# Will this change to a Trainium2 kernel pass its check?

The kernel runs 3 model parts in a row (bitnet, griffin, tinyllama) on the 8 cores of one Trainium2 chip. It is written with Tile and Bass and kept as a source tree under src/, which a build step joins into one file. The check builds it, runs it in the instruction-level simulator with the race detector on, and compares the outputs with a reference. The source before the change passes.

## The change

~~~diff
--- a/src/bitnet/attend.py
+++ b/src/bitnet/attend.py
@@ -58,12 +58,12 @@
         to = parts(ar.sb("b_mix"), g)
         for j in range(2):
             q, mask = ar.sb("b_qT")[:, j, span(g)], (a, ar.sb("tri")[:n, :n])
-            out.append(Unit(k, len(out), q, ar.sb("b_kT")[:, 0, : a + n], ar.sb("b_v")[:, :, 0, :], mask, to[j]))
+            out.append(Unit(k, len(out), q, ar.sb("b_kT")[:, 0, : a + n], ar.sb("b_kv")[:, :, 1, 0, :], mask, to[j]))
         at = 0 if n == P else P
         q, mask = ar.sb("b_qx")[:, halves(g)], (a, ar.sb("b_maskx")[: n // 2, at : at + n])
-        out.append(Unit(k, len(out), q, ar.sb("b_kT")[:, 1, : a + n], ar.sb("b_v")[:, :, 1, :], mask, to[2]))
+        out.append(Unit(k, len(out), q, ar.sb("b_kT")[:, 1, : a + n], ar.sb("b_kv")[:, :, 1, 1, :], mask, to[2]))
     return out
-def run(k, weave):
+def run(k, before):
     us = units(k)
     def mix(i):
         us[i].mix()
@@ -72,6 +72,7 @@
             k.marks["mix"] = k.ex.gather(mix_landing(k, g), whole(k, "b_mix", g))
     def score(i):
         us[i].score()
-        weave.fill()
+        if i % 3 == 2 and i < 8:
+            before[i // 3 + 1]()
     in_steps([score, lambda i: us[i].soft(), lambda i: us[i].turn(), mix], len(us))
 
--- a/src/bitnet/blocks.py
+++ b/src/bitnet/blocks.py
@@ -1,5 +1,5 @@
 from concourse import bass
-from src.bitnet.config import FF_BLOCKS, FF_TAIL, TOKENS
+from src.bitnet.config import FF_BLOCKS, FF_TAIL, KV_OWN, TOKENS
 from src.common.dims import CORES
 def size(g):
     return TOKENS[g][1]
@@ -18,6 +18,9 @@
     return k.ar.sb(name)[:, part(g)]
 def parts(own, g):
     return [own[:, part(g)][:, s] for s in inner(size(g))]
+def kv_landing(k, g):
+    name, at = (("ex_a", 7680), ("ex_b", 6400), ("ex_b", 7680))[g]
+    return k.ex.view(name, 2 * KV_OWN, at, rows=size(g))
 def mix_landing(k, g):
     return k.ex.view("ex_a", 5 * size(g) // 2, 3 * CORES * TOKENS[g][0])
 def x2_landing(k, g):
--- a/src/bitnet/config.py
+++ b/src/bitnet/config.py
@@ -1,5 +1,6 @@
 T, D = 320, 2560
 CHUNKS = D // 128
+RUN = 4
 HEAD = 128
 TOKENS = ((0, 128), (128, 128), (256, 64))
 HALF_T = T // 2
--- a/src/bitnet/load.py
+++ b/src/bitnet/load.py
@@ -1,10 +1,12 @@
 from concourse import bass
-from src.bitnet.config import FF_BLOCKS, FF_OWN, HALF_T, KV_OWN, T
+from src.bitnet.config import CHUNKS, FF_BLOCKS, FF_OWN, HALF_T, KV_OWN, RUN, T
 from src.common.dims import CORES, P, blocks
 def chunks(w, cols):
     return w[:, cols].rearrange("(k p) n -> p k n", p=P)
-def by_partition(w, cols):
-    return w.rearrange("(p k) n -> p k n", p=P)[:, :, cols]
+def in_runs(w, cols):
+    return w.rearrange("(a p b) n -> p a b n", p=P, b=RUN)[:, :, :, cols]
+def by_run(t):
+    return t.rearrange("p (a b) n -> p a b n", b=RUN)
 def own(k):
     return bass.ds(k.core(k.nc.sync).id * 256, 256)
 def extra(k):
@@ -21,8 +23,10 @@
     x, half, m = k.ins["bitnet_x"][:, extra(k)], k.core(k.nc.sync).half, HALF_T // 5
     both = x[:256].rearrange("(g p) n -> p g n", g=2)[bass.ds(half * 2 * m, 2 * m)]
     return [(t[:, :2, :], both), (t[:m, 2, :], x[256:T][bass.ds(half * m, m)])]
-def square(name, cols, rows=chunks):
-    return lambda k, t: [(t[:], rows(k.ins[name], cols(k)))]
+def square(name, cols):
+    return lambda k, t: [(t[:], chunks(k.ins[name], cols(k)))]
+def first(name, cols):
+    return lambda k, t: [(by_run(t[:])[:, a], in_runs(k.ins[name], cols(k))[:, a]) for a in range(CHUNKS // RUN)]
 def up(part):
     def pieces(k, t):
         out = []
@@ -42,8 +46,8 @@
     return pieces
 LOADS = {
     "b_x0": x_rows(0), "b_x1": x_rows(1), "b_x2r": x_rows(2), "b_rope": rope,
-    "b_wkv": lambda k, t: [(t[:, s], by_partition(k.ins[f"bitnet_w_{n}"], slice(0, KV_OWN))) for s, n in enumerate("kv")],
-    "b_wq": square("bitnet_w_q", own, by_partition), "b_wqx": square("bitnet_w_q", extra, by_partition),
+    "b_wkv": lambda k, t: [(by_run(t[:, s]), in_runs(k.ins[f"bitnet_w_{n}"], slice(0, KV_OWN))) for s, n in enumerate("kv")],
+    "b_wq": first("bitnet_w_q", own), "b_wqx": first("bitnet_w_q", extra),
     "b_xown": lambda k, t: [(t[:], k.ins["bitnet_x"][:256, own(k)].rearrange("(b p) n -> p b n", p=P))],
     "b_xownb": lambda k, t: [(t[:], k.ins["bitnet_x"][256:T, own(k)])], "b_xext": x_extra,
     "b_wo": square("bitnet_w_o", own), "b_wox": square("bitnet_w_o", extra),
@@ -51,7 +55,8 @@
     "b_wd": down(own, False), "b_wdt": down(own, True), "b_wdx": down(extra, False), "b_wdtx": down(extra, True),
 }
 def gains_in(k):
-    k.stream.issue(k.ar.sb("b_ga"), [(k.ar.sb("b_ga")[:], k.ins["bitnet_g_a"].rearrange("(p k) -> p k", p=P))], "small")
+    t, g = k.ar.sb("b_ga"), k.ins["bitnet_g_a"].rearrange("(a p b) -> p a b", p=P, b=RUN)
+    k.stream.issue(t, [(t[:].rearrange("p (a b) -> p a b", b=RUN), g)], "small")
 def gains(k):
     gm, core = k.ins["bitnet_g_m"].rearrange("(k p) -> k p", p=P), k.core(k.nc.sync)
     k.cols.add("b_gm", gm[bass.ds(core.id * 2, 2), :])
@@ -60,5 +65,4 @@
 def clear(k):
     nc, ar = k.nc, k.ar
     nc.gpsimd.memset(ar.sb("b_rope")[64:, :, 2, :], 0.0)
-    nc.gpsimd.memset(ar.sb("b_kvrow")[64:, :, 2, :], 0.0)
 
--- a/src/bitnet/norm_in.py
+++ b/src/bitnet/norm_in.py
@@ -1,18 +1,21 @@
 from src.bitnet.blocks import inner, size, whole
-from src.bitnet.config import CHUNKS, D, EPS, SCALE, T, TOKENS
+from src.bitnet.config import CHUNKS, D, EPS, RUN, SCALE, T, TOKENS
 from src.common.dims import ACT, ALU, BF, P, blocks
 from src.common.matmul import Turns
 from src.common.norms import columns_to_rows, rsqrt_mean
 from src.common.pipeline import Pipeline, scale_rows
 def x_rows(k, b):
     return k.ar.sb(("b_x0", "b_x1", "b_x2r")[b])
+def columns(c):
+    a, b = divmod(c, RUN)
+    return slice(P * RUN * a + b, P * RUN * (a + 1), RUN)
 def turn_x(k):
     nc, ar = k.nc, k.ar
     xT, ident, gain = ar.sb("b_xT"), ar.sb("ident"), ar.sb("b_ga32")
     nc.vector.tensor_copy(gain[:], ar.sb("b_ga")[:])
     def work(c, ps):
         for b, (a, m) in enumerate(blocks(T)):
-            last = nc.tensor.matmul(ps[:, a : a + m], x_rows(k, b)[:, c::CHUNKS], ident[:m, :m], start=True, stop=True)
+            last = nc.tensor.matmul(ps[:, a : a + m], x_rows(k, b)[:, columns(c)], ident[:m, :m], start=True, stop=True)
         return last
     def leave(engine, c, ps):
         return scale_rows(nc, engine, xT[:, c, :], ps[:], gain[:, c : c + 1], ACT.Copy)
--- a/src/bitnet/plan.py
+++ b/src/bitnet/plan.py
@@ -10,12 +10,12 @@
     Item("b_wkv", (P, 2, CHUNKS, KV_OWN), BF, LOAD, B_KV),
     Item("b_ga", (P, CHUNKS), BF, LOAD, B_IN),
     Item("b_ga32", (P, CHUNKS), F32, LOAD, B_IN),
-    Item("b_kvrow", (P, 2, 3, KV_OWN), BF, LOAD, B_Q),
-    Item("b_kall", (P, 3, 640), BF, B_Q, B_Q),
-    Item("b_vall", (P, 3, 640), BF, B_Q, B_Q),
-    Item("b_xown", (P, 2, 256), BF, LOAD, B_Q),
-    Item("b_xownb", (64, 256), BF, LOAD, B_Q),
-    Item("b_xext", (64, 3, P), BF, LOAD, B_Q),
+    Item("b_kvrow", (P, 3, 2, KV_OWN), BF, B_KV, B_Q),
+    Item("b_kvall", (P, 3, 2, 640), BF, B_Q, B_Q),
+    Item("b_kv", (P, 3, 2, 2, P), BF, B_Q, B_ATTN),
+    Item("b_xown", (P, 2, 256), BF, LOAD, B_ATTN),
+    Item("b_xownb", (64, 256), BF, LOAD, B_ATTN),
+    Item("b_xext", (64, 3, P), BF, LOAD, B_ATTN),
     Item("b_xT", (P, CHUNKS, T), BF, B_IN, B_ATTN),
     Item("b_xres", (P, OWN), F32, B_IN, B_OUT),
     Item("b_stat", (P, 16), F32, LOAD, B_DOWN),
@@ -23,7 +23,7 @@
     Item("b_rstd", (P, T), F32, B_IN, B_Q),
     Item("b_cosq", (P, T), F32, B_IN, B_ATTN),
     Item("b_sinq", (P, T), F32, B_IN, B_ATTN),
-    Item("b_turn", (P, T), F32, B_Q, B_ATTN, 4),
+    Item("b_turn", (P, T), BF, B_Q, B_ATTN, 6),
     Item("b_wq", (P, CHUNKS, 256), BF, LOAD, B_Q),
     Item("b_wqx", (P, CHUNKS, P), BF, LOAD, B_ATTN),
     Item("b_wo", (P, CHUNKS, 256), BF, LOAD, B_OUT),
@@ -36,13 +36,10 @@
     Item("b_wdx", (P, CORES, FF_BLOCKS, P), BF, B_OUT, B_DOWN),
     Item("b_wdt", (FF_TAIL, CORES, 256), BF, B_Q, B_DOWN),
     Item("b_wdtx", (FF_TAIL, CORES, P), BF, B_OUT, B_DOWN),
-    Item("b_krow", (P, 3, 2, P), BF, B_Q, B_Q),
     Item("b_krot", (P, 3, 2, P), BF, B_Q, B_Q),
-    Item("b_ktmp", (P, 4, 3, 2, 64), BF, B_Q, B_Q),
+    Item("b_ktmp", (P, 3, 4, 2, 64), BF, B_Q, B_Q),
     Item("b_kT", (P, 2, T), BF, B_Q, B_ATTN),
-    Item("b_v", (P, 3, 2, P), BF, B_Q, B_ATTN),
-    Item("b_qT", (P, 3, T), BF, B_Q, B_ATTN),
-    Item("b_q2", (P, T), F32, B_ATTN, B_ATTN),
+    Item("b_qT", (P, 2, T), BF, B_Q, B_ATTN),
     Item("b_qx", (P, HALF_T), BF, B_Q, B_ATTN),
     Item("b_masks", (64, 2, 192), BF, LOAD, B_IN),
     Item("b_maskx", (64, 192), BF, LOAD, B_ATTN),
@@ -68,6 +65,6 @@
 BANKS = {
     "b_x": (0, 1, 2, 3), "b_stat": (4,), "b_tables": (5, 6), "b_kv": (6, 5, 0), "b_q": (6, 7, 5),
     "b_s": (0, 1), "b_turn": (2, 3), "b_mix": (4,),
-    "b_out": (6, 7, 5), "b_up": (0, 1, 2, 3), "b_tail": (5,), "b_down": (6, 7, 4), "b_rows": (4, 5),
+    "b_out": (6, 7, 5), "b_up": (0, 1, 2, 3, 6, 7), "b_tail": (5,), "b_down": (6, 7, 4), "b_rows": (4, 5),
 }
 
--- a/src/bitnet/qkv.py
+++ b/src/bitnet/qkv.py
@@ -1,69 +1,54 @@
 from concourse import bass
-from src.bitnet.blocks import halves, mine, size, span
+from src.bitnet.blocks import halves, kv_landing, mine, size, span
 from src.bitnet.config import CHUNKS, KV_OWN, T, TOKENS
-from src.common.dims import ALU, BF, P, blocks
+from src.common.dims import ALU, BF, P
 from src.common.matmul import Sum, accumulate
-def kv(k):
-    nc, ar = k.nc, k.ar
-    w, own = ar.sb("b_wkv"), ar.sb("b_kvrow")
-    for b, (a, m) in enumerate(blocks(T)):
-        ps = ar.bank("b_kv", b, (P, 2 * KV_OWN), k.f32)
-        accumulate(nc, ps[:m].rearrange("p (s n) -> p s n", s=2), [(ar.sb("b_xT")[:, c, a : a + m], w[:, :, c]) for c in range(CHUNKS)])
-        src = ps[:m].rearrange("p (s n) -> p s n", s=2)
-        nc.vector.tensor_scalar(own[:m, :, b, :], src, ar.sb("b_stat")[:m, 3 + b : 4 + b], None, ALU.mult)
-    for s in range(2):
-        k.marks["kv"] = k.ex.gather(landing(k, s), own[:, s].rearrange("p b n -> p (b n)"))
-def landing(k, s):
-    return k.ex.view("ex_b", 3 * KV_OWN, s * 8 * 3 * KV_OWN)
-def pick(k):
-    nc, ar = k.nc, k.ar
-    for s, (row, name, engine) in enumerate((("b_kall", "b_krow", nc.vector), ("b_vall", "b_v", nc.scalar))):
-        every, t = ar.sb(row), ar.sb(name)
-        copy = nc.scalar.copy if s else nc.vector.tensor_copy
-        got = landing(k, s).rearrange("p r (b n) -> p b r n", b=3)
-        for b in range(3):
-            copy(every[:, b].rearrange("p (r n) -> p r n", r=8), got[:, b])
-        copy(t[:, :, 0, :], every[:, :, bass.ds(k.core(engine).pair * P, P)])
-        copy(t[:, :, 1, :], every[:, :, 512:640])
-def turn_keys(k):
-    nc, ar = k.nc, k.ar
-    row, out, tmp = (ar.sb(n) for n in ("b_krow", "b_krot", "b_ktmp"))
-    lo, hi = row[:, :, :, :64], row[:, :, :, 64:]
-    cos, sin = (ar.sb("b_rope")[:, i].unsqueeze(2).broadcast_to([P, 3, 2, 64]) for i in range(2))
-    nc.vector.tensor_tensor(tmp[:, 0], hi, sin, ALU.mult)
-    nc.vector.tensor_tensor(tmp[:, 1], lo, cos, ALU.mult)
-    nc.vector.tensor_tensor(out[:, :, :, :64], tmp[:, 1], tmp[:, 0], ALU.subtract)
-    nc.vector.tensor_tensor(tmp[:, 2], lo, sin, ALU.mult)
-    nc.vector.tensor_tensor(tmp[:, 3], hi, cos, ALU.mult)
-    nc.vector.tensor_tensor(out[:, :, :, 64:], tmp[:, 3], tmp[:, 2], ALU.add)
-    for g in range(2):
-        ps = ar.bank("b_turn", g, (P, T), BF)
-        for b, (a, m) in enumerate(blocks(T)):
-            nc.tensor.transpose(ps[:, a : a + m], out[:m, b, g, :], ar.sb("ident")[:m, :m])
-        nc.scalar.copy(ar.sb("b_kT")[:, g, :], ps[:])
-def rotate(k, engine, out, q, cos, sin):
-    a, b = k.ar.next("b_turn"), k.ar.next("b_turn")
-    engine.tensor_tensor(a[:], q[:], cos[:], ALU.mult)
-    engine.tensor_tensor(b[:64], q[64:], sin[64:], ALU.mult)
-    engine.tensor_tensor(b[64:], q[:64], sin[:64], ALU.mult)
-    engine.tensor_tensor(out, a[:], b[:], ALU.add)
+def kv(k, g):
+    nc, ar, n = k.nc, k.ar, size(g)
+    ps, own = ar.bank("b_kv", g, (P, 2, KV_OWN), k.f32), ar.sb("b_kvrow")[:n, g]
+    accumulate(nc, ps[:n], [(ar.sb("b_xT")[:, c, span(g)], ar.sb("b_wkv")[:, :, c]) for c in range(CHUNKS)])
+    nc.vector.tensor_scalar(own, ps[:n], ar.sb("b_stat")[:n, 3 + g : 4 + g], None, ALU.mult)
+    k.marks["kv"] = k.ex.gather(kv_landing(k, g), own.rearrange("p s n -> p (s n)"))
+def pick(k, g):
+    nc, ar, n = k.nc, k.ar, size(g)
+    copy, mult, add = nc.vector.tensor_copy, ALU.mult, ALU.add
+    every, own = ar.sb("b_kvall")[:n, g], ar.sb("b_kv")[:n, g]
+    copy(every.rearrange("p s (r n) -> p s r n", r=8), kv_landing(k, g).rearrange("p r (s n) -> p s r n", s=2))
+    copy(own[:, :, 0, :], every[:, :, bass.ds(k.core(nc.vector).pair * P, P)])
+    copy(own[:, :, 1, :], every[:, :, 512:640])
+    row, out, tmp = own[:, 0], ar.sb("b_krot")[:n, g], ar.sb("b_ktmp")[:n, g]
+    lo, hi = row[:, :, :64], row[:, :, 64:]
+    cos, sin = (ar.sb("b_rope")[:n, i, g].unsqueeze(1).broadcast_to([n, 2, 64]) for i in range(2))
+    tt = nc.vector.tensor_tensor
+    tt(tmp[:, 0], hi, sin, mult)
+    tt(tmp[:, 1], lo, cos, mult)
+    tt(out[:, :, :64], tmp[:, 1], tmp[:, 0], ALU.subtract)
+    tt(tmp[:, 2], lo, sin, mult)
+    tt(tmp[:, 3], hi, cos, mult)
+    tt(out[:, :, 64:], tmp[:, 3], tmp[:, 2], add)
+def turn_keys(k, g):
+    nc, ar, n = k.nc, k.ar, size(g)
+    ps = ar.bank("b_turn", g, (P, 2, n), BF)
+    for i in range(2):
+        nc.tensor.transpose(ps[:, i, :], ar.sb("b_krot")[:n, g, i, :], ar.sb("ident")[:n, :n])
+    nc.scalar.copy(ar.sb("b_kT")[:, :, span(g)], ps[:])
 def queries(k, j):
     nc, ar = k.nc, k.ar
     ps = ar.bank("b_q", j, (P, T), k.f32)
-    s = Sum(nc, ps[:], CHUNKS)
     w = ar.sb("b_wqx") if j == 2 else ar.sb("b_wq")[:, :, j * P : j * P + P]
-    def piece(c):
-        def go():
-            s.add([(w[:, i, :], ar.sb("b_xT")[:, i, :]) for i in range(c, c + 4)])
-        return go
-    def leave():
-        out = ar.sb("b_qT")[:, j, :]
+    parts = [ar.next("b_turn") for _ in range(2)]
+    def sums():
+        accumulate(nc, ps[:], [(w[:, c, :], ar.sb("b_xT")[:, c, :]) for c in range(CHUNKS)])
+    def products():
+        for t, table in zip(parts, ("b_cosq", "b_sinq")):
+            nc.vector.tensor_tensor(t[:], ps[:], ar.sb(table)[:], ALU.mult)
+    def rotated():
+        out = ar.bank("b_q", j, (P, T), k.f32)
+        accumulate(nc, out[:], [(ar.sb("ident")[:], parts[0][:]), (ar.sb("swap")[:], parts[1][:])])
         if j < 2:
-            rotate(k, nc.vector, out, ps, ar.sb("b_cosq"), ar.sb("b_sinq"))
+            nc.scalar.copy(ar.sb("b_qT")[:, j, :], out[:])
             return
-        nc.scalar.copy(ar.sb("b_q2")[:], ps[:])
-        rotate(k, nc.gpsimd, out, ar.sb("b_q2"), ar.sb("b_cosq"), ar.sb("b_sinq"))
         for g in range(len(TOKENS)):
-            nc.gpsimd.tensor_copy(ar.sb("b_qx")[:, halves(g)], out[:, span(g)][:, mine(k, size(g), nc.gpsimd)])
-    return [piece(c) for c in range(0, CHUNKS, 4)] + [leave]
+            nc.scalar.copy(ar.sb("b_qx")[:, halves(g)], out[:, span(g)][:, mine(k, size(g), nc.scalar)])
+    return sums, products, rotated
 
--- a/src/common/consts.py
+++ b/src/common/consts.py
@@ -1,18 +1,19 @@
 from src.common.arena import Item
 from src.common.dims import ALU, BF, F32, P
-from src.common.stages import B_ATTN, LOAD
+from src.common.stages import B_ATTN, B_UP, LOAD
 MASKED = -(2.0**100)
 BANKS = {"warm0": (0,), "warm4": (4,), "warm7": (7,)}
 def items(last):
     return [
         Item("ident", (P, P), BF, 0, last),
         Item("ident32", (P, P), F32, 0, last),
+        Item("swap", (P, P), BF, 0, B_ATTN),
         Item("ones", (P, 512), BF, 0, last),
         Item("ones32", (P, P), F32, 0, last),
         Item("tri", (P, P), BF, 0, last),
         Item("expo", (P, 4), F32, 0, last),
         Item("rows1", (P, P), BF, LOAD, B_ATTN),
-        Item("rows", (P, P), BF, LOAD, B_ATTN),
+        Item("rows", (P, P), BF, LOAD, B_UP),
         Item("cols", (P, P), F32, 0, last),
     ]
 def warm(nc, ar, bank, n, width=512, ps=None):
@@ -26,6 +27,8 @@
     nc.gpsimd.memset(ar.sb("expo")[:], -0.5)
     nc.gpsimd.affine_select(ar.sb("ident32")[:], ar.sb("ones32")[:], [[-1, P]], ALU.is_equal, 0.0, base=0, channel_multiplier=1)
     nc.vector.tensor_copy(ar.sb("ident")[:], ar.sb("ident32")[:])
+    for h in range(2):
+        nc.vector.tensor_copy(ar.sb("swap")[:, 64 * h : 64 * h + 64], ar.sb("ident32")[:, 64 - 64 * h : 128 - 64 * h])
     nc.gpsimd.memset(ar.sb("tri")[:], 0.0)
     nc.gpsimd.affine_select(ar.sb("tri")[:], ar.sb("tri")[:], [[-1, P]], ALU.is_ge, MASKED, base=0, channel_multiplier=1)
 class Columns:
--- a/src/griffin/plan.py
+++ b/src/griffin/plan.py
@@ -11,15 +11,15 @@
     Item("g_wg", (P, CHUNKS, FF_OWN), BF, B_DOWN, G_UP),
     Item("g_wm", (P, CHUNKS, FF_OWN), BF, B_DOWN, G_UP),
     Item("g_wd", (P, FF_BLOCKS, D), BF, B_DOWN, G_DOWN),
-    Item("g_col", (P, 32), F32, B_DOWN, G_DOWN),
+    Item("g_col", (P, 32), F32, B_UP, G_DOWN),
     Item("g_xg", (P, OWN), BF, B_UP, G_PROJ),
     Item("g_sq", (P, OWN), BF, B_UP, G_OUT),
     Item("g_part", (1, 2 * T), F32, B_UP, G_UP),
     Item("g_rstd", (P, T), F32, B_DOWN, G_PROJ),
     Item("g_rstd0", (P, TH), F32, G_UP, G_UP),
     Item("g_rstd1", (P, TH), F32, G_UP, G_UP),
-    Item("g_diag", (P, TAPS, 2, P), BF, B_DOWN, G_PROJ),
-    Item("g_pad", (P, 2, T + TAPS - 1), BF, B_DOWN, G_PROJ),
+    Item("g_diag", (P, TAPS, 2, P), BF, B_UP, G_PROJ),
+    Item("g_pad", (P, 2, T + TAPS - 1), BF, B_UP, G_PROJ),
     Item("g_tmp", (P, TH), F32, B_DOWN, G_UP, 8),
     Item("g_side", (P, 2, T), F32, B_DOWN, G_GATE),
     Item("g_u", (P, 2, T), F32, B_DOWN, G_GATE),
--- a/src/schedule.py
+++ b/src/schedule.py
@@ -1,7 +1,6 @@
 from src.bitnet import attend, down, load, norm_in, out, qkv, up
 from src.common import consts
 from src.common.dims import ACT
-from src.common.weave import Weave
 from src.griffin import down as g_down
 from src.griffin import enter, gates, proj, rates
 from src.griffin import load as g_load
@@ -15,17 +14,16 @@
 from src.tinyllama import qkv as t_qkv
 def start(k):
     nc, stream = k.nc, k.stream
-    for engine in (nc.vector, nc.scalar):
-        k.read_index(engine)
+    load.gains_in(k)
+    stream.run("b_rope", queue="small")
     nc.scalar.preload_act_table(ACT.Exp)
+    k.read_index(nc.vector)
     consts.make(nc, k.ar)
     load.clear(k)
-    load.gains_in(k)
     stream.run("b_x0", "b_x1", "b_x2r", "b_wkv")
-    stream.run("b_rope", queue="small")
     k.read_index(nc.sync, nc.gpsimd)
-    consts.warm(nc, k.ar, "warm7", 30)
-    stream.run("b_wq", "b_wqx", "b_wo", "b_xown", "b_xownb", "b_xext")
+    consts.warm(nc, k.ar, "warm7", 20)
+    stream.run("b_wqx", "b_wq", "b_wo", "b_xown", "b_xownb", "b_xext")
     load.gains(k)
     stream.run("b_wox")
     attend.masks(k)
@@ -40,44 +38,47 @@
     tables.rotation(k)
     tables.masks(k)
     tables.zero_queries(k)
+def first_projections(k):
+    for g in range(3):
+        qkv.kv(k, g)
+    k.stream.run("b_wgu0", "b_wgu1", "b_wgu2", after="kv")
+    later_columns(k)
+    k.read_index(k.nc.scalar)
+    norm_in.rope_tables(k)
+    heads = [qkv.queries(k, j) for j in (2, 0, 1)]
+    for i, (sums, products, _) in enumerate(heads):
+        sums()
+        products()
+        if i:
+            heads[i - 1][2]()
+        qkv.pick(k, i)
+    for g in range(2):
+        qkv.turn_keys(k, g)
+    heads[2][2]()
 def bitnet(k):
     start(k)
     norm_in.stats(k)
     norm_in.turn_x(k)
     norm_in.rstd(k)
-    qkv.kv(k)
-    k.stream.run("b_wgu0", "b_wgu1", "b_wgu2", after="kv")
-    later_columns(k)
-    norm_in.rope_tables(k)
-    weave = Weave()
-    weave.add(qkv.queries(k, 0))
-    *second, rotate_second = qkv.queries(k, 1)
-    weave.add(second)
-    weave.rest()
-    rotate_second()
-    weave.add(qkv.queries(k, 2))
-    weave.rest()
-    qkv.pick(k)
-    qkv.turn_keys(k)
+    first_projections(k)
+    attend.run(k, {1: lambda: None, 2: lambda: qkv.turn_keys(k, 2)})
     norm_in.residual(k)
     k.cols.turn("rows1", "b_s")
-    attend.run(k, weave)
-    k.cols.turn("rows", "b_s")
     k.stream.fine = True
     k.nc.gpsimd.memset(k.ar.sb("b_wgut")[:], 0.0)
     for part in range(2):
         up.pack_tails(k, part)
-    consts.warm(k.nc, k.ar, "warm7", 6)
     out.run(k)
     k.stream.run("b_wd", "b_wdt", "b_wdx", "b_wdtx", after="x2_1")
     up.pack_tails(k, 2)
     up.group(k, 0, lambda: out.squares(k, 2))
+    k.cols.turn("rows", "b_s")
+    tables_of_all(k)
     up.group(k, 1)
     k.stream.run("g_wu", "g_wy", "g_wr", "g_wi", after="hid_1")
     down.group(k, 0, lambda: enter.ready(k, 0))
     enter.squares(k, 0)
     up.group(k, 2)
-    tables_of_all(k)
     down.group(k, 1, lambda: enter.ready(k, 1))
     enter.squares(k, 1)
     k.stream.run("g_wo", after="y0_1")
--- a/src/tinyllama/plan.py
+++ b/src/tinyllama/plan.py
@@ -1,6 +1,6 @@
 from src.common.arena import Item
 from src.common.dims import BF, CORES, F32, P
-from src.common.stages import G_DOWN, G_UP, B_DOWN, T_ATTN, T_OUT, T_QKV
+from src.common.stages import G_DOWN, G_UP, B_UP, T_ATTN, T_OUT, T_QKV
 from src.tinyllama.config import B, CHUNKS, D, E, G, KEYS, NB, PAIRS, QUADS, ROWS, S, SC
 ITEMS = [
     Item("t_k", (P, NB, SC * E), BF, G_UP, G_DOWN),
@@ -10,11 +10,11 @@
     Item("t_wk", (P, CHUNKS, 2 * E), BF, G_UP, T_QKV),
     Item("t_wk1", (P, CHUNKS, E), BF, G_UP, T_QKV),
     Item("t_wv", (P, CHUNKS, E), BF, G_UP, T_QKV),
-    Item("t_rot", (P, 2, E), BF, B_DOWN, T_QKV),
-    Item("t_rot32", (P, 3, 2, E), F32, B_DOWN, B_DOWN),
-    Item("t_maskn", (P, 2, NB), BF, B_DOWN, T_ATTN),
-    Item("t_mask4", (P, 4), F32, B_DOWN, T_ATTN),
-    Item("t_mask16", (P, 16), F32, B_DOWN, B_DOWN),
+    Item("t_rot", (P, 2, E), BF, B_UP, T_QKV),
+    Item("t_rot32", (P, 3, 2, E), F32, B_UP, B_UP),
+    Item("t_maskn", (P, 2, NB), BF, B_UP, T_ATTN),
+    Item("t_mask4", (P, 4), F32, B_UP, T_ATTN),
+    Item("t_mask16", (P, 16), F32, B_UP, B_UP),
     Item("t_xg", (P, 2, B), BF, G_DOWN, T_QKV),
     Item("t_sq", (P, 2 * B), BF, G_DOWN, T_QKV),
     Item("t_part", (1, B), F32, G_DOWN, T_QKV),
@@ -24,7 +24,7 @@
     Item("t_rstd", (P, NB), F32, T_QKV, T_QKV),
     Item("t_qb", (P, 4, NB), BF, T_QKV, T_QKV),
     Item("t_kb", (P, NB), BF, T_QKV, T_QKV),
-    Item("t_qs", (P, QUADS, 2, 32), BF, B_DOWN, T_ATTN),
+    Item("t_qs", (P, QUADS, 2, 32), BF, B_UP, T_ATTN),
     Item("t_knew", (P, NB), BF, T_QKV, T_ATTN),
     Item("t_vnew", (NB, E), BF, T_QKV, T_ATTN),
     Item("t_p", (P, 2, KEYS), BF, T_ATTN, T_ATTN),
~~~

## Review

Nothing has been printed yet beyond the change itself, which moves tile lifetimes, exchange landings, PSUM banks and engine order. This call is to find out how the arena places tiles, how banks are allotted, and what happens when lifetimes end.

~~~text
$ cat -n src/common/arena.py | sed -n '1,80p'
1	from dataclasses import dataclass
2	from src.common.dims import row_bytes
3	SBUF_BYTES = 206 * 1024
4	BANK_BYTES = 2048
5	BANKS = 8
6	ALIGN = 64
7	@dataclass(frozen=True)
8	class Item:
9	    name: str
10	    shape: tuple
11	    dtype: object
12	    first: int
13	    last: int
14	    copies: int = 1
15	    def one(self):
16	        return -(-row_bytes(self.shape, self.dtype) // ALIGN) * ALIGN
17	    def bytes(self):
18	        return self.one() * self.copies
19	def pack(items):
20	    placed, offsets = [], {}
21	    for it in sorted(items, key=lambda i: (-i.bytes(), i.first, i.name)):
22	        live = sorted((o, o + n) for o, n, a, b in placed if a <= it.last and it.first <= b)
23	        at = 0
24	        for lo, hi in live:
25	            if lo - at >= it.bytes():
26	                break
27	            at = max(at, hi)
28	        assert at + it.bytes() <= SBUF_BYTES, f"arena: no room for {it.name} at {at}, {it.bytes()} bytes"
29	        assert it.name not in offsets, f"arena: {it.name} is listed twice"
30	        offsets[it.name] = at
31	        placed.append((at, it.bytes(), it.first, it.last))
32	    return offsets
33	class Arena:
34	    def __init__(self, tc, stack, items, banks):
35	        self.items = {it.name: it for it in items}
36	        self.offsets = pack(items)
37	        self.pool = stack.enter_context(tc.sbuf_pool(name="arena", bufs=1))
38	        self.banks = stack.enter_context(tc.psum_pool(name="banks", bufs=1))
39	        self.plan = banks
40	        self.tiles, self.turn, self.made = {}, {}, 0
41	    def _tile(self, it, copy):
42	        self.made += 1
43	        tag = f"{it.name}_{self.made}"
44	        return self.pool.tile(list(it.shape), it.dtype, name=tag, tag=tag, offset=self.offsets[it.name] + copy * it.one())
45	    def sb(self, name):
46	        if name not in self.tiles:
47	            self.tiles[name] = self._tile(self.items[name], 0)
48	        return self.tiles[name]
49	    def next(self, name):
50	        it = self.items[name]
51	        n = self.turn.get(name, 0)
52	        self.turn[name] = n + 1
53	        return self._tile(it, n % it.copies)
54	    def bank(self, name, i, shape, dtype):
55	        k = self.plan[name][i % len(self.plan[name])]
56	        assert k * BANK_BYTES + row_bytes(shape, dtype) <= BANKS * BANK_BYTES, shape
57	        self.made += 1
58	        tag = f"bank{k}_{self.made}"
59	        return self.banks.tile(list(shape), dtype, name=tag, tag=tag, offset=k * BANK_BYTES)
~~~

arena.py shows that pack places by size and stage interval, and that a tile is made at first use (line 46); bank makes a new tile per request. This call is to find out the whole list of bitnet tiles with their lifetimes and shapes in the plan before the change.

~~~text
$ cat -n src/bitnet/plan.py | sed -n '1,75p'
1	from src.bitnet.config import CHUNKS, D, FF_BLOCKS, FF_OWN, FF_TAIL, HALF_T, KV_OWN, OWN, T, TOKENS
2	from src.common.arena import Item
3	from src.common.dims import BF, CORES, F32, P
4	from src.common.stages import B_ATTN, B_DOWN, B_IN, B_KV, B_OUT, B_Q, B_UP, G_OUT, LOAD, T_OUT
5	ITEMS = [
6	    Item("b_x0", (P, D), BF, LOAD, B_IN),
7	    Item("b_x1", (P, D), BF, LOAD, B_IN),
8	    Item("b_x2r", (64, D), BF, LOAD, B_IN),
9	    Item("b_junk", (P, 3, D), BF, B_IN, B_IN),
10	    Item("b_wkv", (P, 2, CHUNKS, KV_OWN), BF, LOAD, B_KV),
11	    Item("b_ga", (P, CHUNKS), BF, LOAD, B_IN),
12	    Item("b_ga32", (P, CHUNKS), F32, LOAD, B_IN),
13	    Item("b_kvrow", (P, 2, 3, KV_OWN), BF, LOAD, B_Q),
14	    Item("b_kall", (P, 3, 640), BF, B_Q, B_Q),
15	    Item("b_vall", (P, 3, 640), BF, B_Q, B_Q),
16	    Item("b_xown", (P, 2, 256), BF, LOAD, B_Q),
17	    Item("b_xownb", (64, 256), BF, LOAD, B_Q),
18	    Item("b_xext", (64, 3, P), BF, LOAD, B_Q),
19	    Item("b_xT", (P, CHUNKS, T), BF, B_IN, B_ATTN),
20	    Item("b_xres", (P, OWN), F32, B_IN, B_OUT),
21	    Item("b_stat", (P, 16), F32, LOAD, B_DOWN),
22	    Item("b_rope", (P, 2, 3, 64), BF, LOAD, B_Q),
23	    Item("b_rstd", (P, T), F32, B_IN, B_Q),
24	    Item("b_cosq", (P, T), F32, B_IN, B_ATTN),
25	    Item("b_sinq", (P, T), F32, B_IN, B_ATTN),
26	    Item("b_turn", (P, T), F32, B_Q, B_ATTN, 4),
27	    Item("b_wq", (P, CHUNKS, 256), BF, LOAD, B_Q),
28	    Item("b_wqx", (P, CHUNKS, P), BF, LOAD, B_ATTN),
29	    Item("b_wo", (P, CHUNKS, 256), BF, LOAD, B_OUT),
30	    Item("b_wox", (P, CHUNKS, P), BF, LOAD, B_OUT),
31	    Item("b_wgu0", (P, 8, 2 * FF_OWN), BF, LOAD, B_UP),
32	    Item("b_wgu1", (P, 8, 2 * FF_OWN), BF, LOAD, B_UP),
33	    Item("b_wgu2", (P, 4, 2 * FF_OWN), BF, LOAD, B_UP),
34	    Item("b_wgut", (P, CHUNKS, P), BF, B_ATTN, B_UP),
35	    Item("b_wd", (P, CORES, FF_BLOCKS, 256), BF, B_Q, B_DOWN),
36	    Item("b_wdx", (P, CORES, FF_BLOCKS, P), BF, B_OUT, B_DOWN),
37	    Item("b_wdt", (FF_TAIL, CORES, 256), BF, B_Q, B_DOWN),
38	    Item("b_wdtx", (FF_TAIL, CORES, P), BF, B_OUT, B_DOWN),
39	    Item("b_krow", (P, 3, 2, P), BF, B_Q, B_Q),
40	    Item("b_krot", (P, 3, 2, P), BF, B_Q, B_Q),
41	    Item("b_ktmp", (P, 4, 3, 2, 64), BF, B_Q, B_Q),
42	    Item("b_kT", (P, 2, T), BF, B_Q, B_ATTN),
43	    Item("b_v", (P, 3, 2, P), BF, B_Q, B_ATTN),
44	    Item("b_qT", (P, 3, T), BF, B_Q, B_ATTN),
45	    Item("b_q2", (P, T), F32, B_ATTN, B_ATTN),
46	    Item("b_qx", (P, HALF_T), BF, B_Q, B_ATTN),
47	    Item("b_masks", (64, 2, 192), BF, LOAD, B_IN),
48	    Item("b_maskx", (64, 192), BF, LOAD, B_ATTN),
49	    Item("b_p", (P, T), BF, B_ATTN, B_ATTN, 6),
50	    Item("b_pT", (P, 3, P), BF, B_ATTN, B_ATTN, 3),
51	    Item("b_soft", (P, 4), F32, B_ATTN, B_ATTN, 6),
52	    Item("b_mix", (P, OWN), BF, B_ATTN, B_OUT),
53	    Item("b_mixh", (P, CHUNKS, HALF_T), BF, B_OUT, B_OUT),
54	    Item("b_hidh", (P, FF_BLOCKS, CORES, HALF_T), BF, B_UP, B_DOWN),
55	    Item("b_hidth", (FF_TAIL, CORES, HALF_T), BF, B_UP, B_DOWN),
56	    Item("b_x2", (P, OWN), F32, B_OUT, B_DOWN),
57	    Item("b_x2g", (P, OWN), BF, B_OUT, B_UP),
58	    Item("b_sq", (P, OWN), BF, B_OUT, B_UP),
59	    Item("b_part", (1, T), F32, B_OUT, B_UP),
60	    *(Item(f"b_rstd2_{g}", (P, n), F32, B_UP, B_UP) for g, (_, n) in enumerate(TOKENS)),
61	    Item("b_act", (P, 3, P), F32, B_UP, B_UP, 3),
62	    *(Item(f"b_hid{g}", (P, FF_BLOCKS * n), BF, B_UP, B_DOWN) for g, (_, n) in enumerate(TOKENS)),
63	    *(Item(f"b_hidt{g}", (FF_TAIL, n), BF, B_UP, B_DOWN) for g, (_, n) in enumerate(TOKENS)),
64	    Item("b_y", (P, OWN), BF, B_UP, G_OUT),
65	    Item("b_yrow", (P, 3, 256), BF, B_DOWN, T_OUT),
66	    Item("b_yrowx", (64, 3, P), BF, B_DOWN, T_OUT),
67	]
68	BANKS = {
69	    "b_x": (0, 1, 2, 3), "b_stat": (4,), "b_tables": (5, 6), "b_kv": (6, 5, 0), "b_q": (6, 7, 5),
70	    "b_s": (0, 1), "b_turn": (2, 3), "b_mix": (4,),
71	    "b_out": (6, 7, 5), "b_up": (0, 1, 2, 3), "b_tail": (5,), "b_down": (6, 7, 4), "b_rows": (4, 5),
72	}
~~~

The plan held b_v, b_q2 and b_krow, which the change removes. Hazards: pool overlaps, exchange landings, banks 6 and 7 in b_up, the later scalar index, rotary signs. Question: which lines define and use the exchange, marks, index and stream?

~~~text
$ grep -rnE 'k\.ex\b|\.marks|read_index|class |ex_a|ex_b|def gather|b_v\b|b_q2|b_kvrow|b_turn' src
src/griffin/gates.py:12:    sums(k, f"g_gates{h}", blocks, landed(k.ex.view("ex_b", OWN, 4096), h), leave)
src/griffin/gates.py:37:        k.marks[f"g_{h}"] = k.ex.gather(k.ex.view("ex_a", OWN)[:, :, slot(h)], mine)
src/griffin/down.py:6:    return k.ex.view("ex_a", OWN_H, 4096 + h * CORES * OWN_H)
src/griffin/down.py:16:    k.marks[f"y1_{h}"] = k.ex.scatter(landing(k, h), mine[:])
src/griffin/proj.py:45:    k.marks[f"u_{h}"] = k.ex.gather(k.ex.view("ex_b", OWN, 4096)[:, :, slot(h)], mine)
src/griffin/enter.py:6:    return k.ex.view("ex_b", OWN_H, h * CORES * OWN_H)
src/griffin/enter.py:12:    k.marks[f"y0_{h}"] = k.ex.gather(landing(k, h), mine)
src/griffin/enter.py:18:    k.ex.stack(ar.sb("ex_p1")[:, tokens(h)], part)
src/griffin/up.py:9:    acts = landed(k.ex.view("ex_b", OWN), h)
src/griffin/out.py:16:            k.marks[f"x2b_{h}"] = k.ex.gather(k.ex.view("ex_b", OWN)[:, :, slot(h)], mine)
src/griffin/out.py:19:    sums(k, f"g_out{h}", blocks, landed(k.ex.view("ex_a", OWN), h), leave)
src/griffin/out.py:22:    k.ex.stack(ar.sb("ex_p0")[:, tokens(h)], part)
src/schedule.py:19:        k.read_index(engine)
src/schedule.py:26:    k.read_index(nc.sync, nc.gpsimd)
src/common/rank0.py:11:class RowSink:
src/common/rank0.py:15:        k.ex.claim(self.rows[:, :])
src/common/rank0.py:17:        self.sem = self.k.ex.free.pop(0)
src/common/rank0.py:18:        tc, cc = self.k.tc, self.k.ex.cc
src/common/rank0.py:30:            k.ex.cc.wait_inc(self.sem, total, acquire=[self.rows[:, :]])
src/common/rank0.py:33:                wait_for(k.tc, copy, k.marks[after], "the exchange goes first")
src/common/kit.py:7:class Core:
src/common/kit.py:14:class Kit:
src/common/kit.py:22:        self.marks = {}
src/common/kit.py:25:    def read_index(self, *engines):
src/common/arena.py:8:class Item:
src/common/arena.py:33:class Arena:
src/common/stream.py:15:class Stream:
src/common/stream.py:31:            wait_for(tc, section, self.k.marks[after], "the exchange goes first")
src/common/weave.py:1:class Weave:
src/common/consts.py:31:class Columns:
src/common/matmul.py:2:class Sum:
src/common/matmul.py:13:class Turns:
src/common/exchange.py:5:BUFFERS = {"ex_a": (P, 9216, BF), "ex_b": (P, 9216, BF), "ex_t": (48, 2560, BF), "ex_p0": (CORES, 320, F32), "ex_p1": (CORES, 512, F32)}
src/common/exchange.py:7:class Exchange:
src/common/exchange.py:26:    def gather(self, every, mine):
src/common/pipeline.py:2:class Pipeline:
src/common/pipeline.py:28:class Chain:
src/tinyllama/enter.py:12:        k.marks["y1"] = k.ex.gather(k.ex.view("ex_b", 2 * B), ar.sb("t_xg")[:].rearrange("p j b -> p (j b)"))
src/tinyllama/enter.py:15:        k.ex.stack(ar.sb("ex_p1")[:, :B], ar.sb("t_part")[:])
src/tinyllama/enter.py:19:    every = k.ex.view("ex_b", 2 * B).rearrange("p r (j b) -> p (r j) b", j=2)
(73 lines in all)
~~~

The grep pointed to exchange.py line 5: ex_a and ex_b each hold 9216 columns. This call is to find out how view, claim, gather and stack pick a region, a semaphore and a wait, and whether the new landings fit.

~~~text
$ cat -n src/common/exchange.py | sed -n '1,80p'
1	from src.common.arena import Item
2	from src.common.dims import BF, CORES, F32, GROUPS, P
3	from src.common.stages import LAST, LOAD
4	SENDS = 40
5	BUFFERS = {"ex_a": (P, 9216, BF), "ex_b": (P, 9216, BF), "ex_t": (48, 2560, BF), "ex_p0": (CORES, 320, F32), "ex_p1": (CORES, 512, F32)}
6	ITEMS = [Item(n, (p, c), t, LOAD, LAST) for n, (p, c, t) in BUFFERS.items()]
7	class Exchange:
8	    def __init__(self, tc, stack, arena):
9	        self.tc, self.scope, self.ar = tc, stack, arena
10	        self.bufs = [arena.sb(n)[:] for n in BUFFERS]
11	    def claim(self, buf):
12	        self.bufs.append(buf)
13	    def open(self):
14	        self.cc = self.scope.enter_context(self.tc.collective(replica_groups=GROUPS, shared_outs=self.bufs, sems=SENDS))
15	        self.free = list(self.cc.sems)
16	    def view(self, name, width, at=0, rows=None):
17	        buf = self.ar.sb(name)
18	        n = buf.shape[0] if rows is None else rows
19	        return buf[:n, at : at + CORES * width].rearrange("p (r f) -> p r f", r=CORES)
20	    def _send(self, every, mine, **pattern):
21	        sem = self.free.pop(0)
22	        inc = self.cc.remote_dma_broadcast_einops(every, mine, remote_sem=sem, **pattern)
23	        sent = self.cc.last_trigger
24	        self.cc.wait_inc(sem, inc, acquire=[every])
25	        return sent
26	    def gather(self, every, mine):
27	        return self._send(every, mine, repeat="R p f -> S p R f")
28	    def scatter(self, every, mine):
29	        return self._send(every, mine, rearrange="R p S f -> S p R f")
30	    def stack(self, every, mine):
31	        return self._send(every, mine, repeat="R p f -> S (R p) f")
~~~

This call is to find out what the landing helpers of blocks.py for mix, x2 and hid occupy in ex_a and ex_b, next to the new kv_landing.

~~~text
$ cat -n src/bitnet/blocks.py | sed -n '1,60p'
1	from concourse import bass
2	from src.bitnet.config import FF_BLOCKS, FF_TAIL, TOKENS
3	from src.common.dims import CORES
4	def size(g):
5	    return TOKENS[g][1]
6	def span(g):
7	    a, n = TOKENS[g]
8	    return slice(a, a + n)
9	def halves(g):
10	    a, n = TOKENS[g]
11	    return slice(a // 2, (a + n) // 2)
12	def part(g):
13	    a, n = TOKENS[g]
14	    return slice(5 * a // 2, 5 * (a + n) // 2)
15	def inner(n):
16	    return slice(0, n), slice(n, 2 * n), slice(2 * n, 5 * n // 2)
17	def whole(k, name, g):
18	    return k.ar.sb(name)[:, part(g)]
19	def parts(own, g):
20	    return [own[:, part(g)][:, s] for s in inner(size(g))]
21	def mix_landing(k, g):
22	    return k.ex.view("ex_a", 5 * size(g) // 2, 3 * CORES * TOKENS[g][0])
23	def x2_landing(k, g):
24	    return k.ex.view("ex_b", 5 * size(g) // 2, CORES * part(g).start) if g < 2 else k.ex.view("ex_a", 5 * size(g) // 2, 7680)
25	def hid_landing(k, g):
26	    return k.ex.view("ex_a", FF_BLOCKS * size(g), FF_BLOCKS * CORES * TOKENS[g][0])
27	def tail_landing(k, g):
28	    return k.ex.view("ex_t", size(g), CORES * TOKENS[g][0], rows=FF_TAIL)
29	def moving(every, g):
30	    s = inner(size(g))
31	    full = [(2 * r + j, every[:, r, s[j]]) for j in range(2) for r in range(CORES)]
32	    return full + [(16 + q, every[:, q::4, s[2]]) for q in range(4)]
33	def mine(k, n, engine=None):
34	    return bass.ds(k.core(engine or k.nc.vector).half * (n // 2), n // 2)
35	def half_moving(k, every, g, t):
36	    n, copy = size(g), k.nc.vector.tensor_copy
37	    s = inner(n)
38	    for j in range(2):
39	        copy(t[:, j:16:2, :], every[:, :, s[j]][:, :, mine(k, n)])
40	    extra = every.rearrange("p (h q) f -> p h q f", h=2)[:, bass.ds(k.core(k.nc.vector).half, 1), :, s[2]]
41	    copy(t[:, 16:, :], extra.squeeze(1))
42	    return [(c, t[:, c, :]) for cs in (range(0, 16, 2), range(1, 16, 2), range(16, 20)) for c in cs]
~~~

The landings of ex_a at 7680 also serve x2 group 2. Hazard: rope load before the sync index. Question: does load.py read a core index in rope, and which loads use queue small?

~~~text
$ cat -n src/bitnet/load.py | sed -n '1,70p'
1	from concourse import bass
2	from src.bitnet.config import FF_BLOCKS, FF_OWN, HALF_T, KV_OWN, T
3	from src.common.dims import CORES, P, blocks
4	def chunks(w, cols):
5	    return w[:, cols].rearrange("(k p) n -> p k n", p=P)
6	def by_partition(w, cols):
7	    return w.rearrange("(p k) n -> p k n", p=P)[:, :, cols]
8	def own(k):
9	    return bass.ds(k.core(k.nc.sync).id * 256, 256)
10	def extra(k):
11	    return bass.ds(k.core(k.nc.sync).quad * P + 2048, P)
12	def x_rows(b):
13	    a, m = blocks(T)[b]
14	    return lambda k, t: [(t[:], k.ins["bitnet_x"][a : a + m, :])]
15	def rope(k, t):
16	    pieces = []
17	    for i, name in enumerate(("bitnet_cos", "bitnet_sin")):
18	        pieces += [(t[:, i, :2, :], k.ins[name][:256].rearrange("(b p) n -> p b n", p=P)), (t[:64, i, 2, :], k.ins[name][256:T])]
19	    return pieces
20	def x_extra(k, t):
21	    x, half, m = k.ins["bitnet_x"][:, extra(k)], k.core(k.nc.sync).half, HALF_T // 5
22	    both = x[:256].rearrange("(g p) n -> p g n", g=2)[bass.ds(half * 2 * m, 2 * m)]
23	    return [(t[:, :2, :], both), (t[:m, 2, :], x[256:T][bass.ds(half * m, m)])]
24	def square(name, cols, rows=chunks):
25	    return lambda k, t: [(t[:], rows(k.ins[name], cols(k)))]
26	def up(part):
27	    def pieces(k, t):
28	        out = []
29	        for i, name in enumerate(("bitnet_w_gate", "bitnet_w_up")):
30	            w = k.ins[name]
31	            rows = w[:2048].rearrange("(r j p) n -> j p r n", j=2, p=P)[part] if part < 2 else chunks(w[2048:], slice(0, FF_OWN))
32	            out.append((t[:, :, i * FF_OWN : (i + 1) * FF_OWN], rows))
33	        return out
34	    return pieces
35	def down(cols, tail):
36	    def pieces(k, t):
37	        w = k.ins["bitnet_w_down"].rearrange("(r f) n -> r f n", f=FF_OWN)
38	        if tail:
39	            return [(t[:], w[:, FF_BLOCKS * P :, :].rearrange("r p n -> p r n")[:, :, cols(k)])]
40	        body = w[:, : FF_BLOCKS * P, :].rearrange("r (j p) n -> p r j n", p=P)
41	        return [(t[:, r], body[:, r, :, cols(k)]) for r in range(CORES)]
42	    return pieces
43	LOADS = {
44	    "b_x0": x_rows(0), "b_x1": x_rows(1), "b_x2r": x_rows(2), "b_rope": rope,
45	    "b_wkv": lambda k, t: [(t[:, s], by_partition(k.ins[f"bitnet_w_{n}"], slice(0, KV_OWN))) for s, n in enumerate("kv")],
46	    "b_wq": square("bitnet_w_q", own, by_partition), "b_wqx": square("bitnet_w_q", extra, by_partition),
47	    "b_xown": lambda k, t: [(t[:], k.ins["bitnet_x"][:256, own(k)].rearrange("(b p) n -> p b n", p=P))],
48	    "b_xownb": lambda k, t: [(t[:], k.ins["bitnet_x"][256:T, own(k)])], "b_xext": x_extra,
49	    "b_wo": square("bitnet_w_o", own), "b_wox": square("bitnet_w_o", extra),
50	    "b_wgu0": up(0), "b_wgu1": up(1), "b_wgu2": up(2),
51	    "b_wd": down(own, False), "b_wdt": down(own, True), "b_wdx": down(extra, False), "b_wdtx": down(extra, True),
52	}
53	def gains_in(k):
54	    k.stream.issue(k.ar.sb("b_ga"), [(k.ar.sb("b_ga")[:], k.ins["bitnet_g_a"].rearrange("(p k) -> p k", p=P))], "small")
55	def gains(k):
56	    gm, core = k.ins["bitnet_g_m"].rearrange("(k p) -> k p", p=P), k.core(k.nc.sync)
57	    k.cols.add("b_gm", gm[bass.ds(core.id * 2, 2), :])
58	    k.cols.add("b_gm", gm[bass.ds(core.quad + 16, 1), :])
59	    k.cols.load("rows1", "rows")
60	def clear(k):
61	    nc, ar = k.nc, k.ar
62	    nc.gpsimd.memset(ar.sb("b_rope")[64:, :, 2, :], 0.0)
63	    nc.gpsimd.memset(ar.sb("b_kvrow")[64:, :, 2, :], 0.0)
~~~

Rope reads no core index (load.py 15-19). This call is to find out what attend.py reads and writes, in which engine order, to compare with the per-group version.

~~~text
$ cat -n src/bitnet/attend.py | sed -n '1,80p'
1	from concourse import bass
2	from src.bitnet.blocks import halves, mix_landing, parts, span, whole
3	from src.bitnet.config import T, TOKENS
4	from src.common.consts import MASKED
5	from src.common.dims import ALU, BF, P, blocks
6	from src.common.matmul import accumulate
7	from src.common.softmax import exp_rows
8	from src.common.weave import in_steps
9	def masks(k):
10	    nc, ar = k.nc, k.ar
11	    both = ar.sb("b_masks")
12	    nc.gpsimd.memset(both[:], 0.0)
13	    for h in range(2):
14	        for at, n in ((0, P), (P, P // 2)):
15	            one = both[: n // 2, h, at : at + n]
16	            nc.gpsimd.affine_select(one, one, [[-1, n]], ALU.is_ge, MASKED, base=n // 2 * h, channel_multiplier=1)
17	    nc.gpsimd.tensor_copy(ar.sb("b_maskx")[:], both[:, bass.ds(k.core(nc.gpsimd).half, 1), :].squeeze(1))
18	class Unit:
19	    def __init__(self, k, n, q, kT, v, mask, out):
20	        self.k, self.n, self.q, self.kT, self.v, self.mask, self.out = k, n, q, kT, v, mask, out
21	        self.m, self.keys = q.shape[1], kT.shape[1]
22	    def score(self):
23	        k, m, keys = self.k, self.m, self.keys
24	        nc, ar = k.nc, k.ar
25	        at, rows = self.mask
26	        self.s = ar.bank("b_s", self.n, (P, T), k.f32)
27	        nc.tensor.matmul(self.s[:m, :keys], self.q, self.kT, start=True, stop=False)
28	        nc.tensor.matmul(self.s[:m, at : at + rows.shape[1]], ar.sb("ident")[:m, :m], rows, start=False, stop=True)
29	    def soft(self):
30	        k, m, keys = self.k, self.m, self.keys
31	        nc, ar = k.nc, k.ar
32	        self.st, self.e = ar.next("b_soft"), ar.next("b_p")
33	        exp_rows(nc, self.e[:m, :keys], self.s[:m, :keys], self.st[:m, 0:1], self.st[:m, 1:2])
34	    def turn(self):
35	        k, m, keys = self.k, self.m, self.keys
36	        nc, ar = k.nc, k.ar
37	        p = ar.next("b_p")
38	        nc.vector.reciprocal(self.st[:m, 2:3], self.st[:m, 1:2])
39	        nc.vector.tensor_scalar(p[:m, :keys], self.e[:m, :keys], self.st[:m, 2:3], None, ALU.mult)
40	        self.pT, ps = ar.next("b_pT"), ar.bank("b_turn", self.n, (P, 3, P), BF)
41	        parts = blocks(keys)
42	        for c, (a, w) in enumerate(parts):
43	            nc.tensor.transpose(ps[:w, c, :m], p[:m, a : a + w], ar.sb("ident")[:m, :m])
44	        full = sum(w == P for _, w in parts)
45	        copy = nc.vector.tensor_copy if self.n % 2 else nc.scalar.copy
46	        copy(self.pT[:, :full, :m], ps[:, :full, :m])
47	        if full < len(parts):
48	            w = parts[-1][1]
49	            copy(self.pT[:w, full, :m], ps[:w, full, :m])
50	    def mix(self):
51	        k, m = self.k, self.m
52	        mix = k.ar.bank("b_mix", 0, (P, P), k.f32)
53	        accumulate(k.nc, mix[:, :m], [(self.v[:w, c, :], self.pT[:w, c, :m]) for c, (_, w) in enumerate(blocks(self.keys))])
54	        k.nc.scalar.copy(self.out, mix[:, :m])
55	def units(k):
56	    ar, out = k.ar, []
57	    for g, (a, n) in enumerate(TOKENS):
58	        to = parts(ar.sb("b_mix"), g)
59	        for j in range(2):
60	            q, mask = ar.sb("b_qT")[:, j, span(g)], (a, ar.sb("tri")[:n, :n])
61	            out.append(Unit(k, len(out), q, ar.sb("b_kT")[:, 0, : a + n], ar.sb("b_v")[:, :, 0, :], mask, to[j]))
62	        at = 0 if n == P else P
63	        q, mask = ar.sb("b_qx")[:, halves(g)], (a, ar.sb("b_maskx")[: n // 2, at : at + n])
64	        out.append(Unit(k, len(out), q, ar.sb("b_kT")[:, 1, : a + n], ar.sb("b_v")[:, :, 1, :], mask, to[2]))
65	    return out
66	def run(k, weave):
67	    us = units(k)
68	    def mix(i):
69	        us[i].mix()
70	        if i % 3 == 2:
71	            g = i // 3
72	            k.marks["mix"] = k.ex.gather(mix_landing(k, g), whole(k, "b_mix", g))
73	    def score(i):
74	        us[i].score()
75	        weave.fill()
76	    in_steps([score, lambda i: us[i].soft(), lambda i: us[i].turn(), mix], len(us))
~~~

attend.py score can call turn_keys(k, 2) at unit 5. New hazard: b_krot ends at B_Q but is then read among B_ATTN tiles b_p and b_pT. Question: which griffin items share the arena?

~~~text
$ cat -n src/griffin/plan.py | sed -n '1,75p'
1	from src.common.arena import Item
2	from src.common.dims import BF, CORES, F32, P
3	from src.common.stages import B_DOWN, B_UP, G_DOWN, G_GATE, G_OUT, G_PROJ, G_UP, T_OUT
4	from src.griffin.config import CHUNKS, D, FF_BLOCKS, FF_OWN, OWN, OWN_H, T, TAPS, TH
5	ITEMS = [
6	    Item("g_wu", (P, CHUNKS, 256), BF, B_UP, G_PROJ),
7	    Item("g_wy", (P, CHUNKS, 256), BF, B_UP, G_PROJ),
8	    Item("g_wr", (P, CHUNKS, 256), BF, B_UP, G_GATE),
9	    Item("g_wi", (P, CHUNKS, 256), BF, B_UP, G_GATE),
10	    Item("g_wo", (P, CHUNKS, 256), BF, B_UP, G_OUT),
11	    Item("g_wg", (P, CHUNKS, FF_OWN), BF, B_DOWN, G_UP),
12	    Item("g_wm", (P, CHUNKS, FF_OWN), BF, B_DOWN, G_UP),
13	    Item("g_wd", (P, FF_BLOCKS, D), BF, B_DOWN, G_DOWN),
14	    Item("g_col", (P, 32), F32, B_DOWN, G_DOWN),
15	    Item("g_xg", (P, OWN), BF, B_UP, G_PROJ),
16	    Item("g_sq", (P, OWN), BF, B_UP, G_OUT),
17	    Item("g_part", (1, 2 * T), F32, B_UP, G_UP),
18	    Item("g_rstd", (P, T), F32, B_DOWN, G_PROJ),
19	    Item("g_rstd0", (P, TH), F32, G_UP, G_UP),
20	    Item("g_rstd1", (P, TH), F32, G_UP, G_UP),
21	    Item("g_diag", (P, TAPS, 2, P), BF, B_DOWN, G_PROJ),
22	    Item("g_pad", (P, 2, T + TAPS - 1), BF, B_DOWN, G_PROJ),
23	    Item("g_tmp", (P, TH), F32, B_DOWN, G_UP, 8),
24	    Item("g_side", (P, 2, T), F32, B_DOWN, G_GATE),
25	    Item("g_u", (P, 2, T), F32, B_DOWN, G_GATE),
26	    Item("g_ub", (P, OWN), BF, B_DOWN, G_GATE),
27	    Item("g_gate", (P, 6, TH), F32, G_GATE, G_GATE, 4),
28	    Item("g_trail", (P, 2, T), F32, G_GATE, G_GATE),
29	    Item("g_mix", (P, OWN), BF, G_GATE, G_OUT),
30	    Item("g_x2", (P, OWN), F32, G_OUT, G_DOWN),
31	    Item("g_x2g", (P, OWN), BF, G_OUT, G_UP),
32	    Item("g_part0", (P, CORES, OWN_H), BF, G_UP, G_DOWN),
33	    Item("g_part1", (P, CORES, OWN_H), BF, G_UP, G_DOWN),
34	    Item("g_hid0", (P, FF_BLOCKS * TH), BF, G_UP, G_DOWN),
35	    Item("g_hid1", (P, FF_BLOCKS * TH), BF, G_UP, G_DOWN),
36	    Item("g_y", (P, OWN), BF, G_DOWN, T_OUT),
37	    Item("g_yrow", (P, 2, 256), BF, G_DOWN, T_OUT),
38	]
39	BANKS = {
40	    "g_stat": (5,), "g_conv": (5, 1), "g_proj0": (0, 1, 2, 3), "g_proj1": (4, 6, 7, 0),
41	    "g_gates0": (0, 1, 6, 7), "g_gates1": (2, 3, 4, 0), "g_out0": (1, 6), "g_out1": (2, 3),
42	    "g_up0": (0, 1, 2, 3), "g_up1": (4, 6, 7, 0), "g_down0": (1, 2), "g_down1": (3, 5), "g_sum": (0, 4, 6, 7), "g_rows": (4,),
43	}
~~~

b_krot is 1536 bytes with B_Q as last stage. The pack worked out at 138752 for b_krot after b_kv (135680 + 3072), while b_p sits at 36864, b_pT at 40704 and b_mix at 115200, so they miss it. Next: b_up gains banks 6 and 7. Question: how does up.group hold its banks?

~~~text
$ cat -n src/bitnet/up.py | sed -n '1,80p'
1	from src.bitnet.blocks import hid_landing, moving, size, tail_landing, x2_landing
2	from src.bitnet.out import rstd_spread, rstd_sum
3	from src.bitnet.config import CHUNKS, FF_BLOCKS, FF_OWN, FF_TAIL
4	from src.common.dims import ACT, ALU, P
5	from src.common.matmul import accumulate
6	def square_relu(k, g, tile, out, gate, up, rows, at=0):
7	    t, rstd = k.ar.next("b_act"), k.ar.sb(f"b_rstd2_{g}")
8	    a, b, c = (t[:rows, i, : size(g)] for i in range(3))
9	    def body(op):
10	        first = op("dve", lambda e: e.scalar_tensor_tensor(a, gate[:rows], 0.0, rstd[:rows], ALU.max, ALU.mult))
11	        other = op("dve", lambda e: e.tensor_tensor(b, up[at : at + rows], rstd[at : at + rows], ALU.mult))
12	        squared = op("act", lambda e: e.activation(c, a, ACT.Square), first)
13	        op("pool", lambda e: e.tensor_tensor(out, c, b, ALU.mult), other, squared)
14	    k.chain.run([t, rstd, tile, gate] + [up] * (up is not gate), body)
15	def weight(k, c, at):
16	    t = k.ar.sb(f"b_wgu{c % 2}")[:, c // 2] if c < 16 else k.ar.sb("b_wgu2")[:, c - 16]
17	    return t[:, at : at + P]
18	def pack_tails(k, part):
19	    chunks = (slice(0, 16, 2), slice(1, 16, 2), slice(16, 20))[part]
20	    for i in range(2):
21	        src = k.ar.sb(f"b_wgu{part}")[:, :, i * FF_OWN + FF_BLOCKS * P : (i + 1) * FF_OWN]
22	        k.nc.vector.tensor_copy(k.ar.sb("b_wgut")[:, chunks, 64 * i : 64 * i + FF_TAIL], src)
23	def group(k, g, between=lambda: None):
24	    nc, ar, n, held = k.nc, k.ar, size(g), None
25	    acts = moving(x2_landing(k, g), g)
26	    for j in range(FF_BLOCKS):
27	        ps = [ar.bank("b_up", 2 * (FF_BLOCKS * g + j) + i, (P, n), k.f32) for i in range(2)]
28	        for i in range(2):
29	            accumulate(nc, ps[i][:], [(weight(k, c, i * FF_OWN + j * P), a) for c, a in acts])
30	            if (j, i) == (0, 0):
31	                between()
32	        if j == 0:
33	            rstd_sum(k, g)
34	            held = ps
35	            continue
36	        if j == 1:
37	            rstd_spread(k, g)
38	            leave(k, g, 0, held)
39	        leave(k, g, j, ps)
40	    k.marks[f"hid_{g}"] = k.ex.gather(hid_landing(k, g), ar.sb(f"b_hid{g}")[:])
41	    ps, tail = ar.bank("b_tail", 0, (P, n), k.f32), ar.sb(f"b_hidt{g}")
42	    accumulate(nc, ps[:], [(ar.sb("b_wgut")[:, c, :], a) for c, a in acts])
43	    square_relu(k, g, tail, tail[:], ps, ps, FF_TAIL, 64)
44	    k.ex.gather(tail_landing(k, g), tail[:])
45	def leave(k, g, j, ps):
46	    hid = k.ar.sb(f"b_hid{g}")
47	    square_relu(k, g, hid, hid[:, j * size(g) : (j + 1) * size(g)], ps[0], ps[1], P)
~~~

up.py 27 steps through indices whose pairs stay apart with six banks. The tables are next. This call is to find out what zero_pad and tap_matrices in proj.py write and read, and on which engines.

~~~text
$ cat -n src/griffin/proj.py | sed -n '1,50p'
1	from src.common.dims import ACT, ALU, P
2	from src.common.matmul import Sum
3	from src.griffin.config import CHUNKS, OWN, TAPS, TH, slot, tokens
4	from src.griffin.enter import landing, rstd_spread, rstd_sum
5	def landed(every, h):
6	    return [every[:, c // 2, slot(h)][:, (c % 2) * TH : (c % 2 + 1) * TH] for c in range(CHUNKS)]
7	def block(w, j, acts):
8	    return [(w[:, c, j * P : j * P + P], a) for c, a in enumerate(acts)]
9	def sums(k, banks, blocks, acts, leave, first=0):
10	    for i, (w, j) in enumerate(blocks):
11	        ps = k.ar.bank(banks, first + i, (P, TH), k.f32)
12	        Sum(k.nc, ps[:], len(acts)).add(block(w, j, acts))
13	        leave(i, ps)
14	def run(k, h):
15	    ar, every, ps = k.ar, landing(k, h), []
16	    acts = [every[:, c // 2, (c % 2) * TH : (c % 2 + 1) * TH] for c in range(CHUNKS)]
17	    steps = [lambda: None, lambda: rstd_sum(k, h), lambda: rstd_spread(k, h), lambda: None]
18	    sums(k, f"g_proj{h}", [(ar.sb(w), j) for w in ("g_wu", "g_wy") for j in range(2)], acts, lambda i, p: (ps.append(p), steps[i]()))
19	    for j in range(2):
20	        u(k, h, j, ps[j])
21	    for j in range(2):
22	        side(k, h, j, ps[2 + j])
23	    convolve(k, h)
24	def scaled(k, h, ps):
25	    t = k.ar.next("g_tmp")
26	    k.nc.vector.tensor_tensor(t[:], ps[:], k.ar.sb("g_rstd")[:, tokens(h)], ALU.mult)
27	    return t
28	def u(k, h, j, ps):
29	    t = scaled(k, h, ps)
30	    pad = k.ar.sb("g_pad")[:, j, TAPS - 1 :]
31	    k.nc.scalar.activation(pad[:, tokens(h)], t[:], ACT.Identity, bias=k.cols.col("g_b_u", j))
32	def tap_matrices(k):
33	    for i in range(TAPS):
34	        for j in range(2):
35	            tap = k.cols.col("g_taps", 2 * i + j)
36	            k.nc.vector.tensor_scalar(k.ar.sb("g_diag")[:, i, j, :], k.ar.sb("ident")[:], tap, None, ALU.mult)
37	def convolve(k, h):
38	    nc, ar, at = k.nc, k.ar, tokens(h)
39	    ps = ar.bank("g_conv", h, (P, 2, TH), k.f32)
40	    mine = ar.sb("g_ub")[:, slot(h)]
41	    for j in range(2):
42	        pad = ar.sb("g_pad")[:, j, :]
43	        Sum(nc, ps[:, j, :], TAPS).add([(ar.sb("g_diag")[:, i, j, :], pad[:, h * TH + i : h * TH + i + TH]) for i in range(TAPS)])
44	    nc.scalar.copy(mine, ps[:].rearrange("p j t -> p (j t)"))
45	    k.marks[f"u_{h}"] = k.ex.gather(k.ex.view("ex_b", OWN, 4096)[:, :, slot(h)], mine)
46	    nc.vector.tensor_copy(ar.sb("g_u")[:, :, at], ps[:])
47	def zero_pad(k):
48	    k.nc.gpsimd.memset(k.ar.sb("g_pad")[:, :, : TAPS - 1], 0.0)
49	def side(k, h, j, ps):
50	    t = scaled(k, h, ps)
~~~

This call is to find out what the rotation, masks and zero_queries of tinyllama touch, and which banks and tiles they need.

~~~text
$ cat -n src/tinyllama/tables.py | sed -n '1,70p'
1	from src.common.consts import MASKED
2	from src.common.dims import ALU, AXIS_X
3	from src.tinyllama.config import E, NB
4	def rotation(k):
5	    nc, ar = k.nc, k.ar
6	    t = ar.sb("t_rot32")
7	    same, turn, tmp = (t[:, i] for i in range(3))
8	    nc.gpsimd.memset(same, 1.0)
9	    nc.gpsimd.memset(turn[:, :, 32:], 1.0)
10	    nc.gpsimd.memset(turn[:, :, :32], -1.0)
11	    for h in range(2):
12	        for out, n, base in ((same[:, h, :], E, -E * h), (turn[:, h, 32:], 32, -E * h), (turn[:, h, :32], 32, -E * h - 32)):
13	            nc.gpsimd.affine_select(out, out, [[-1, n]], ALU.is_equal, 0.0, base=base, channel_multiplier=1)
14	    nc.vector.tensor_scalar(tmp, same, k.cols.col("t_cos"), None, ALU.mult)
15	    nc.vector.scalar_tensor_tensor(ar.sb("t_rot")[:], turn, k.cols.col("t_sin"), tmp, ALU.mult, ALU.add)
16	def masks(k):
17	    nc, ar = k.nc, k.ar
18	    nc.gpsimd.memset(ar.sb("t_maskn")[:], 0.0)
19	    nc.gpsimd.memset(ar.sb("t_mask16")[:], 1.0)
20	    todo = [(ar.sb("t_maskn")[:, rb, :], NB, 128 * rb, MASKED) for rb in range(2)] + [(ar.sb("t_mask16")[:], 16, 0, 0.0)]
21	    for out, n, first, fill in todo:
22	        nc.gpsimd.affine_select(out, out, [[-8, n]], ALU.is_ge, fill, base=first, channel_multiplier=1)
23	        nc.gpsimd.affine_select(out, out, [[8, n]], ALU.is_ge, fill, base=7 - first, channel_multiplier=-1)
24	    nc.vector.reduce_sum(ar.sb("t_mask4")[:], ar.sb("t_mask16")[:].rearrange("p (q b) -> p b q", b=4), AXIS_X)
25	def zero_queries(k):
26	    k.nc.gpsimd.memset(k.ar.sb("t_qs")[:], 0.0)
~~~

tap_matrices and zero_pad (proj.py 32-36 and 47-48) and tables.py write g_diag, g_pad and t_ tiles, all moved to B_UP, and ask for no bank. This call is to find out how in_steps orders score, soft, turn and mix, and so where turn_keys(k, 2) falls on bank 2.

~~~text
$ cat -n src/common/weave.py | sed -n '1,50p'
1	class Weave:
2	    def __init__(self):
3	        self.todo = []
4	    def add(self, pieces):
5	        self.todo += pieces
6	    def fill(self, n=1):
7	        for piece in self.todo[:n]:
8	            piece()
9	        self.todo = self.todo[n:]
10	    def rest(self):
11	        self.fill(len(self.todo))
12	def in_steps(steps, n):
13	    for t in range(n + len(steps) - 1):
14	        for s, step in enumerate(steps):
15	            if 0 <= t - s < n:
16	                step(t - s)
~~~

weave.py runs score(5), turn_keys(k, 2), soft(4), turn(3), mix(2): bank 2 was last taken by turn(2). The scalar index is first used in queries. What protects the send source b_kvrow was not shown, nor were the norms or down.py read; these stay open. Question for the check: does the changed kernel build, run free of races and match the reference?

## Verdict

1. The change splits the key and value exchange by token group, rotates queries through a swap matmul, moves turn_keys for group 2 into attention, and retimes tables and banks.
2. Tiles: b_krot ends at B_Q but is read after unit 5 has scored. Packing with arena.py 19-32 puts it at 138752 to 140288; b_p is at 36864, b_pT at 40704, b_mix at 115200. No overlap. The tables (tables.py, proj.py 32-36 and 47-48) write tiles moved to B_UP; g_tmp, which lies over b_wgu2, is used by scaled.
3. Landings: 8 * 160 = 1280 columns, so 7680 to 8960 in ex_a, 6400 to 7680 and 7680 to 8960 in ex_b, of 9216. x2 group 2 reuses ex_a 7680 (blocks.py 24). Peers send it after receiving the mix of this core, which depends on pick having read the landing.
4. Banks: in_steps puts turn_keys(k, 2) after turn(2) on bank 2 and before score(6). In up.py 27 the held pair and the next pair differ.
5. Values: columns(c), in_runs and the gains share row 512a + 4p + b. The swap gives q[m+64] * sin[m+64], as rotate did. Rows from 64 on of group 2 are not read.
6. Index: rope needs none, and scalar reads it before queries.
7. Open: source protection of b_kvrow, bf16 rounding of products, b_down and norms banks. Each weighs as likely harmless.

Forecast: passes.

## The check

~~~text
tile_stack_bitnet_griffin_tinyllama.py: 45 modules, 1688 lines
Relative error of output 0 in the simulator: 5.386e-03
Relative error of output 1 in the simulator: 6.965e-03
Relative error of output 2 in the simulator: 7.028e-03
1 passed
~~~

## What the pass rests on

The check passed with errors from 5.386e-03 to 7.028e-03, so the open points did no harm in it. The question now is whether the position of turn_keys(k, 2), ahead of the score of unit 6, is what makes the group 2 columns of b_kT valid for attention.

The changed kernel makes b_kT columns 256 to 319 inside attend.run, after score(5) and before score(6). Units 6, 7 and 8 read keys up to column 319. Program order of that call is what gives score(6) a written source and a wait on the scalar copy. With turn_keys(k, 2) traced after attend.run, the matmul of unit 6 comes first, and nothing has yet written those columns through b_kT, so its read meets unwritten bytes or bytes of an older tile. The later copy can at best wait for that read.

~~~diff
--- a/src/schedule.py
+++ b/src/schedule.py
@@ -61,7 +61,8 @@
     norm_in.turn_x(k)
     norm_in.rstd(k)
     first_projections(k)
-    attend.run(k, {1: lambda: None, 2: lambda: qkv.turn_keys(k, 2)})
+    attend.run(k, {1: lambda: None, 2: lambda: None})
+    qkv.turn_keys(k, 2)
     norm_in.residual(k)
     k.cols.turn("rows1", "b_s")
     k.stream.fine = True
~~~

Bad read: the simulator stops at the score matmul in attend.py, with a read of b_kT reported as potentially conflicting with an older tensor. The build itself succeeds.

~~~text
tile_stack_bitnet_griffin_tinyllama.py: 45 modules, 1689 lines
E   concourse.bass_interp.WorkerFailure: Worker process crashed during simulation: 1 (exit code 1), 2 (exit code 1), 3 (exit code 1), 4 (exit code 1), 5 (exit code 1), 6 (exit code 1), 7 (exit code 1), 8 (exit code 1)
E   Worker 1 raised RuntimeError: Attempt to read data for sbuf tensor b_kT_70_651 (id: 58) accessed memory that's potentially conflicting with
E     - b_x2r_17_156 (debug: Some(OpDebugInfo(OpDebugInfoData { op_name: None, tensorizer_id: None, filename: Some("tile_stack_bitnet_griffin_tinyllama.py"), lineno: Some(150), bass_funcname: Some("common_arena__Arena._tile"), kernel_name: Some("test_tile_stack_bitnet_griffin_tinyllama:timed_kernel"), 
E    [len(self.mem_ids) = 225]
E   caused by RuntimeError: in instruction I-741: OpDebugInfo(OpDebugInfoData { op_name: None, tensorizer_id: None, filename: Some("tile_stack_bitnet_griffin_tinyllama.py"), lineno: Some(686), bass_funcname: Some("bitnet_attend__Unit.score"), kernel_name: Some("test_tile_stack_bitnet_griffin_tinyllama:timed_kernel"), 
E   (The other workers' errors are in this exception's `raised`, and on stderr.)
1 failed
~~~

## Why

In src/schedule.py the changed kernel hands qkv.turn_keys(k, 2) to attend.run, and score in src/bitnet/attend.py calls it after unit 5 has scored. Columns 256 to 319 of b_kT are therefore written in program order before units 6 to 8 read keys up to 319, and that version passed. With the call moved behind attend.run, the run failed in Unit.score: a read of b_kT was potentially conflicting with b_x2r. The message does not name the unit. The runs do not isolate the other parts of the change, such as the landings, the six b_up banks or the lifetime of b_krot. In these runs attention held where turn_keys wrote the b_kT columns before the scores that read them, and failed where the group 2 columns came after.

Read before the verdict: src/common/arena.py:1-80, src/bitnet/plan.py:1-75, src/common/exchange.py:1-80, src/bitnet/blocks.py:1-60, src/bitnet/load.py:1-70, src/bitnet/attend.py:1-80, src/griffin/plan.py:1-75, src/bitnet/up.py:1-80, src/griffin/proj.py:1-50, src/tinyllama/tables.py:1-70, src/common/weave.py:1-50.
